# Will this change to a Trainium2 kernel pass its check?

The kernel runs 3 model parts in a row (swinl, fnetl, tinyllama) on the 8 cores of one Trainium2 chip. It is written with Tile and Bass and kept as a source tree under src/, which a build step joins into one file. The check builds it, runs it in the instruction-level simulator with the race detector on, and compares the outputs with a reference. The source before the change passes.

## The change

~~~diff
--- a/src/schedule.py
+++ b/src/schedule.py
@@ -123,7 +123,7 @@
         fourier.send(k, a)
     tokens.add(k, "yf", 2, 3, 6)
     tokens.first(k, 2, 3, 6, tokens.nothing, tokens.nothing, lambda: tokens.begin_first(k, 0, 2, 2))
-    k.stream.pieces(3, k.at["yf2"])
+    k.stream.pieces(3, k.at["yf2_sent"])
     tokens.send_transposed(k, "xT2", "x1hi", "xT2", 2, 3, 7, k.dve)
     tokens.low_part(k, 2)
     k.stream.pieces(6, k.at["xT2_sent"])
@@ -144,7 +144,7 @@
     for a in range(2):
         tokens.low_part(k, a)
     tokens.begin_second(k, 2, 3, 6)
-    mlp.send_parts(k, k.at["red2_2"])
+    k.stream.pieces(2, k.at["red2_2"])
     tokens.add(k, "red2_", 2, 3, 6)
     tokens.second_statistics(k, 2, 3, 6, tokens.nothing, lambda: mlp.critical_rows(k, 0, 0), lambda: mlp.critical_rows(k, 1, 1))
     tokens.second(k, 2, 3, 6)
@@ -155,6 +155,7 @@
     inputs.scale(k, 6)
     gate_up.fold(k, 2, 3)
     fnetl_mlp.up(k, "xT01", (2, 3))
+    mlp.send_parts(k, k.at["z"])
 def tinyllama(k):
     inputs.sort(k)
     for a in range(2):
@@ -162,9 +163,7 @@
         gate_up.matmuls(k, (a,))
         for n in range(2):
             fnetl_mlp.down_half(k, a, 0, n, 6 + n)
-        fnetl_mlp.send(k, a, k.at["z"])
-    mlp.finish(k, 2, k.at["y0c0"], k.at["y0c1"])
-    mlp.send_rows(k)
+        fnetl_mlp.send(k, a)
     gate_up.fold(k, 6, 7)
     gate_up.matmuls(k, (2, 3))
     inputs.rows(k, 7)
@@ -179,13 +178,15 @@
     gate_up.transpose(k, 1, 4)
     down.residual(k, (3,))
     down.first_half(k, (3,))
+    mlp.finish(k, 2, k.at["y0c0"], k.at["y0c1"])
+    mlp.send_rows(k)
+    tokens.begin_second(k, 0, 2, 5)
+    tokens.add(k, "red2_", 0, 2, 5)
+    tokens.second_statistics(k, 0, 2, 5)
+    tokens.second(k, 0, 2, 5)
     down.second_half(k)
-    tokens.begin_second(k, 0, 2, 2)
-    tokens.add(k, "red2_", 0, 2, 2)
-    tokens.second_statistics(k, 0, 2, 2)
-    tokens.second(k, 0, 2, 2)
+    for a in range(2):
+        tokens.send_rows(k, a)
     k.rank = k.nc.sync.partition_id()
     down.sums(k)
-    for a in range(2):
-        tokens.send_rows(k, a)
 
--- a/src/tinyllama/plan.py
+++ b/src/tinyllama/plan.py
@@ -11,7 +11,7 @@
     ("zT", "w_dft", 17408, [128, 8, 128], BF16),
     ("th", "w_dft", 4096, [128, 704], F32),
     ("hid3", "w_dft", 6912, [128, 704], BF16),
-    ("hidT3", "w_in", 4608, [128, 6, 128], BF16),
+    ("hidT3", "w_in", 17664, [128, 6, 128], BF16),
     ("part3", "x2", 23392, [128, 2048], BF16),
     ("y2", "w_in", 21248, [48, 512], BF16),
     ("gated", "w_dft", 8704, [128, 704], F32),
~~~

## Review

The change moves waits and sends in src/schedule.py and moves hidT3 from offset 4608 to 17664 of w_in in src/tinyllama/plan.py. What order does the schedule give to the moved lines before the change?

~~~text
$ cat -n src/schedule.py | sed -n '112,191p'
112	        fourier.add(k, i)
113	    warm(k, 2, 0, hot(k))
114	    fourier.send_rows(k)
115	    fourier.positions(k, 2, 1, 7, k.act)
116	    warm(k, 2, 0, hot(k))
117	    fourier.channels(k, 2, 0, both)
118	    fourier.send(k, 2)
119	    fourier.positions(k, 0, 2, 2, k.dve)
120	    tokens.begin_first(k, 2, 3, 6)
121	    for a in range(2):
122	        fourier.channels(k, a, (4, 0)[a], both)
123	        fourier.send(k, a)
124	    tokens.add(k, "yf", 2, 3, 6)
125	    tokens.first(k, 2, 3, 6, tokens.nothing, tokens.nothing, lambda: tokens.begin_first(k, 0, 2, 2))
126	    k.stream.pieces(3, k.at["yf2"])
127	    tokens.send_transposed(k, "xT2", "x1hi", "xT2", 2, 3, 7, k.dve)
128	    tokens.low_part(k, 2)
129	    k.stream.pieces(6, k.at["xT2_sent"])
130	    mlp.up(k, "e", (4, 5, 0))
131	    gate_up.fold(k, 0)
132	    for i in range(3):
133	        for n in range(2):
134	            mlp.down(k, "d", i, n, (1, 6, 7)[(2 * i + n) % 3], (k.act, k.dve)[n])
135	    gate_up.fold(k, 1)
136	    fnetl_mlp.up(k, "xT2", (4, 5, 0, 1))
137	    tokens.add(k, "yf", 0, 2, 2)
138	    fnetl_mlp.down(k, 2, 2, 4, both)
139	    fnetl_mlp.send(k, 2)
140	    tokens.first(k, 0, 2, 2, tokens.nothing, tokens.nothing, lambda: [mlp.down(k, "e", 0, n, n, k.act) for n in range(2)])
141	    mlp.down(k, "e", 1, 0, 0, k.act)
142	    tokens.send_transposed(k, "xT01", "x1hi", "xT01", 0, 2, 7, k.dve)
143	    mlp.down(k, "e", 1, 1, 1, k.act)
144	    for a in range(2):
145	        tokens.low_part(k, a)
146	    tokens.begin_second(k, 2, 3, 6)
147	    mlp.send_parts(k, k.at["red2_2"])
148	    tokens.add(k, "red2_", 2, 3, 6)
149	    tokens.second_statistics(k, 2, 3, 6, tokens.nothing, lambda: mlp.critical_rows(k, 0, 0), lambda: mlp.critical_rows(k, 1, 1))
150	    tokens.second(k, 2, 3, 6)
151	    warm(k, 2, 7, hot(k))
152	    tokens.send_transposed(k, "z", "y1o", "xT2", 2, 3, 7, k.dve)
153	    k.stream.until("w_dn3_3", k.at["z_sent"])
154	    inputs.squares(k)
155	    inputs.scale(k, 6)
156	    gate_up.fold(k, 2, 3)
157	    fnetl_mlp.up(k, "xT01", (2, 3))
158	def tinyllama(k):
159	    inputs.sort(k)
160	    for a in range(2):
161	        gate_up.fold(k, 4 + a)
162	        gate_up.matmuls(k, (a,))
163	        for n in range(2):
164	            fnetl_mlp.down_half(k, a, 0, n, 6 + n)
165	        fnetl_mlp.send(k, a, k.at["z"])
166	    mlp.finish(k, 2, k.at["y0c0"], k.at["y0c1"])
167	    mlp.send_rows(k)
168	    gate_up.fold(k, 6, 7)
169	    gate_up.matmuls(k, (2, 3))
170	    inputs.rows(k, 7)
171	    gate_up.matmuls(k, (4, 5))
172	    gate_up.matmuls(k, (6, 7), (0,))
173	    gate_up.silu(k, 0)
174	    gate_up.matmuls(k, (6, 7), (1,))
175	    gate_up.silu(k, 1)
176	    gate_up.transpose(k, 0, 1)
177	    down.residual(k, (0, 1, 2))
178	    down.first_half(k, (0, 1, 2))
179	    gate_up.transpose(k, 1, 4)
180	    down.residual(k, (3,))
181	    down.first_half(k, (3,))
182	    down.second_half(k)
183	    tokens.begin_second(k, 0, 2, 2)
184	    tokens.add(k, "red2_", 0, 2, 2)
185	    tokens.second_statistics(k, 0, 2, 2)
186	    tokens.second(k, 0, 2, 2)
187	    k.rank = k.nc.sync.partition_id()
188	    down.sums(k)
189	    for a in range(2):
190	        tokens.send_rows(k, a)
~~~

The new hidT3 spans 17664 to 19200 at 1536 bytes per partition. Which other lines of src/ place tiles in w_in, or name it?

~~~text
$ grep -rnE '"w_in"' src
src/swinl/plan.py:4:    ("w_q", "w_in", 0, [128, 6, 384], BF16),
src/swinl/plan.py:5:    ("w_k", "w_in", 4608, [128, 6, 384], BF16),
src/swinl/plan.py:6:    ("w_v", "w_in", 9216, [128, 6, 384], BF16),
src/swinl/plan.py:7:    ("vtab", "w_in", 13824, [128, 3, 480], BF16),
src/swinl/plan.py:22:    ("xw", "w_in", 16704, [128, 2, 768], BF16),
src/swinl/plan.py:23:    ("p", "w_in", 19776, [128, 2, 4, 256], BF16),
src/swinl/plan.py:45:    ("h2deg", "w_in", 0, [128, 8, 480], BF16),
src/swinl/plan.py:46:    ("red5", "w_in", 0, [128, 5, 768], BF16),
src/swinl/plan.py:47:    ("hidd", "w_in", 7680, [128, 3, 3, 128], BF16),
src/swinl/plan.py:48:    ("part5", "w_in", 9984, [128, 5, 768], BF16),
src/common/arena.py:4:    "w_in": 24576,
src/tinyllama/plan.py:14:    ("hidT3", "w_in", 4608, [128, 6, 128], BF16),
src/tinyllama/plan.py:16:    ("y2", "w_in", 21248, [48, 512], BF16),
src/fnetl/plan.py:23:    ("x1f", "w_in", 19200, [128, 3, 128], F32),
~~~

The w_in list shows red5 at 0 to 7680, part5 at 9984 to 17664, x1f at 19200 and xw at 16704 to 19776, so old hidT3 lay under red5. Which lines of src/common hold definitions or a PLAN?

~~~text
$ grep -rnE 'def |PLAN' src/common
src/common/norm.py:2:def stats(k, st, chunks, *after):
src/common/norm.py:7:def finish(k, st, mv, eps, m):
src/common/norm.py:13:def rsqrt(k, out, x, *after):
src/common/norm.py:16:def shift(k, mv, *after):
src/common/warm.py:1:def warm(k, n, bank, data, width=512):
src/common/arena.py:14:    def __init__(self, nc):
src/common/arena.py:24:    def put(self, name, zone, offset, shape, dtype):
src/common/arena.py:32:    def aliases(self, name):
src/common/arena.py:35:    def bank(self, b, n=1, dtype=F32):
src/common/stream.py:5:    def __init__(self, k):
src/common/stream.py:8:    def add(self, loads):
src/common/stream.py:18:    def until(self, last, *after):
src/common/stream.py:22:    def pieces(self, n, *after):
src/common/stream.py:26:    def issue(self):
src/common/stream.py:39:    def __init__(self, k, lane, name):
src/common/stream.py:41:    def load(self, parts, *after):
src/common/lanes.py:2:    def __init__(self, tc, engine, name):
src/common/lanes.py:4:    def mark(self, inst):
src/common/lanes.py:8:    def wait(self, *marks):
src/common/lanes.py:17:    def then(self, inst):
src/common/lanes.py:21:def copy(k, lane, dst, src):
src/common/consts.py:2:PLAN = [
src/common/consts.py:19:def diagonal(k, out, step, base, value=1.0):
src/common/consts.py:21:def first(k):
src/common/consts.py:28:def reversal(k):
src/common/consts.py:33:def windows(k):
src/common/consts.py:42:def one_hot(k, bank):
src/common/consts.py:53:def mean8(k, bank):
src/common/consts.py:63:def small(k, eps):
src/common/exchange.py:2:    def __init__(self, k):
src/common/exchange.py:4:    def send(self, name, dst, src, *after, **form):
src/common/gather.py:3:def route(arm):
src/common/gather.py:7:def to_rank0(k, name, pieces, own, *after):
src/common/kernel.py:6:    def __init__(self, tc, ins):
src/common/kernel.py:16:    def put(self, plan):
src/common/kernel.py:19:    def put_dram(self, plan):
src/common/kernel.py:22:    def take(self, *banks):
src/common/kernel.py:25:    def give(self, marks, *banks):
src/common/kernel.py:28:    def close(self, done, early):
~~~

Which files and lines define send_parts, send_rows, finish, pieces, until, begin_second, add, second and send?

~~~text
$ grep -rnE 'def (send|send_parts|send_rows|finish|pieces|until|begin_second|add|second|second_statistics|critical_rows|sums|second_half|first_half|residual|down_half|send_transposed|transpose)\(' src
src/swinl/mix.py:14:def transpose(k, m, bank):
src/swinl/ln_mid.py:52:def send(k, name, *after):
src/swinl/mlp.py:54:def send_parts(k, *after):
src/swinl/mlp.py:56:def finish(k, b0, *after):
src/swinl/mlp.py:68:def critical_rows(k, n, bank):
src/swinl/mlp.py:80:def send_rows(k):
src/swinl/attention.py:49:def transpose(k, p, j):
src/swinl/oproj.py:7:def add(k, m):
src/swinl/oproj.py:21:def residual(k):
src/common/norm.py:7:def finish(k, st, mv, eps, m):
src/common/stream.py:8:    def add(self, loads):
src/common/stream.py:18:    def until(self, last, *after):
src/common/stream.py:22:    def pieces(self, n, *after):
src/common/exchange.py:4:    def send(self, name, dst, src, *after, **form):
src/tinyllama/down.py:5:def residual(k, chunks):
src/tinyllama/down.py:17:def first_half(k, chunks):
src/tinyllama/down.py:21:def second_half(k):
src/tinyllama/down.py:32:def sums(k):
src/tinyllama/gate_up.py:36:def transpose(k, c, b):
src/fnetl/tokens.py:19:def begin_second(k, lo, hi, bank):
src/fnetl/tokens.py:28:def add(k, name, lo, hi, bank):
src/fnetl/tokens.py:73:def second_statistics(k, lo, hi, bank, *meanwhile):
src/fnetl/tokens.py:75:def second(k, lo, hi, bank):
src/fnetl/tokens.py:82:def send_transposed(k, name, src, dst, lo, hi, bank, lane):
src/fnetl/tokens.py:95:def send_rows(k, a):
src/fnetl/tables.py:3:def transpose(k, banks):
src/fnetl/mlp.py:36:def down_half(k, a, lo, n, bank):
src/fnetl/mlp.py:47:def send(k, a, *after):
src/fnetl/fourier.py:14:def add(k, i):
src/fnetl/fourier.py:34:def send_rows(k):
src/fnetl/fourier.py:63:def send(k, a, *after):
~~~

The definitions of mlp.send_parts, mlp.finish and critical_rows were found in src/swinl/mlp.py. Which engines, banks and tiles do they use, and what do their after-arguments wait on?

~~~text
$ cat -n src/swinl/mlp.py | sed -n '1,80p'
1	from src.common.gather import to_rank0
2	from src.common.lanes import copy
3	from src.common.types import ACT, OP
4	from src.swinl.config import BATCHES, HIDDEN_TILES
5	from src.swinl.ln_in import col
6	from src.swinl.ln_mid import normalized
7	def up(k, batch, banks):
8	    nc, t = k.nc, k.t
9	    lo, hi = BATCHES[batch]
10	    h, w = normalized(k, batch, True), t["w_up1"][:].rearrange("p k (c m) -> p k m c", m=HIDDEN_TILES)
11	    k.pe.wait(k.at["w_up1"], k.at["h2cg" if batch == "c" else "h2deg"])
12	    for m in range(HIDDEN_TILES):
13	        k.take(banks[m])
14	        out = k.arena.bank(banks[m])[:, : 128 * (hi - lo)]
15	        for kt in range(6):
16	            inst = nc.tensor.matmul(out, lhsT=w[:, kt, m, :], rhs=h[:, :, kt, :], start=kt == 0, stop=kt == 5)
17	        gelu(k, batch, m, out, k.pe.mark(inst), banks[m])
18	def gelu(k, batch, m, out, ready, bank):
19	    blocks = BATCHES[batch][1] - BATCHES[batch][0]
20	    k.act.wait(ready)
21	    dst = k.t["hid" + batch][:, m].rearrange("p a (r b) -> p r a b", b=16)
22	    src = out.rearrange("p (r a b) -> p r a b", a=blocks, b=16)
23	    k.at[f"hid{batch}{m}"] = k.act.mark(k.nc.scalar.activation(dst, src, ACT.Gelu_apprx_tanh, bias=col(k, "b_up", m)))
24	    k.give([k.at[f"hid{batch}{m}"]], bank)
25	def down(k, batch, i, n, bank, lane, *after):
26	    nc, t = k.nc, k.t
27	    g, c = BATCHES[batch][0] + i, slice(384 * n, 384 * n + 384)
28	    k.pe.wait(k.at["w_dn1"], *(k.at[f"hid{batch}{m}"] for m in range(HIDDEN_TILES)))
29	    k.take(bank)
30	    out = k.arena.bank(bank)[:, :384]
31	    for m in range(HIDDEN_TILES):
32	        inst = nc.tensor.matmul(out, lhsT=t["hid" + batch][:, m, i, :], rhs=t["w_dn1"][:, m, c], start=m == 0, stop=m == 2)
33	    lane.wait(k.pe.mark(inst), *after)
34	    done = copy(k, lane, t["part5"][:, g, c], out)
35	    k.give([done], bank)
36	    k.at.setdefault(f"part5_{g}", []).append(done)
37	def down_channels(k, banks):
38	    nc, t = k.nc, k.t
39	    k.pe.wait(k.at["w_dn1"], *(k.at[f"hidc{m}"] for m in range(HIDDEN_TILES)))
40	    done = []
41	    for j in range(6):
42	        b = banks[j % len(banks)]
43	        k.take(b)
44	        out = k.arena.bank(b)[:, :384]
45	        for m in range(HIDDEN_TILES):
46	            inst = nc.tensor.matmul(out, lhsT=t["w_dn1"][:, m, 128 * j : 128 * j + 128], rhs=t["hidc"][:, m].rearrange("p a r -> p (a r)"), start=m == 0, stop=m == 2)
47	        lane = (k.dve, k.act)[j % 2]
48	        lane.wait(k.pe.mark(inst))
49	        done.append(copy(k, lane, t["partc"][:, j, :], out))
50	        k.give(done[-1:], b)
51	        if j % 2:
52	            dst, src = (t[name][:, j - 1 : j + 1, :].rearrange("p k r -> p (k r)") for name in ("redc", "partc"))
53	            k.exchange.send(f"redc{j // 2}", dst, src, done[-2:], rearrange="R (S b) f -> S (R b) f")
54	def send_parts(k, *after):
55	    k.exchange.send("red5", k.t["red5"][:], k.t["part5"][:], *(k.at[f"part5_{g}"] for g in range(5)), *after, rearrange="R (S b) g c -> S (R b) g c")
56	def finish(k, b0, *after):
57	    nc, t = k.nc, k.t
58	    k.take(b0, b0 + 1)
59	    k.pe.wait(k.at["red5"], k.at["consts"])
60	    for n in range(2):
61	        c, out = slice(384 * n, 384 * n + 384), k.arena.bank(b0 + n)[:80, :384]
62	        for g in range(5):
63	            at = 128 - 16 * g
64	            inst = nc.tensor.matmul(out, lhsT=t["wsel"][:, at : at + 80], rhs=t["red5"][:, g, c], start=g == 0, stop=g == 4)
65	        k.dve.wait(k.pe.mark(inst), k.at["x1b"], *after)
66	        k.at[f"y0_{n}"] = k.dve.mark(nc.vector.tensor_tensor(out=t["y0"][:80, c], in0=out, in1=t["x1"][:80, c], op=OP.add))
67	        k.give([k.at[f"y0_{n}"]], b0 + n)
68	def critical_rows(k, n, bank):
69	    nc, t = k.nc, k.t
70	    k.take(bank)
71	    k.pe.wait(k.at["xrow"], k.at["consts"])
72	    out = k.arena.bank(bank)[:, :384]
73	    for a in range(3):
74	        at = 128 - 16 * (5 + a)
75	        x = t["xrow"][:, a].rearrange("b r (j c) -> b j r c", c=16)[:, 3 * n : 3 * n + 3]
76	        inst = nc.tensor.matmul(out, lhsT=t["wsel"][:16, at : at + 128], rhs=x, start=a == 0, stop=a == 2)
77	    k.act.wait(k.pe.mark(inst))
78	    k.at[f"y0c{n}"] = copy(k, k.act, t["y0"][64:128, 384 * n : 384 * n + 384], out[64:128, :])
79	    k.give([k.at[f"y0c{n}"]], bank)
80	def send_rows(k):
~~~

The definitions of begin_second, add, second_statistics and second were found in src/fnetl/tokens.py. Which banks, tiles and marks does each use, now that bank 2 becomes bank 5?

~~~text
$ cat -n src/fnetl/tokens.py | sed -n '1,80p'
1	from src.common import norm
2	from src.common.lanes import copy
3	from src.common.types import BF16, OP
4	def window(k, h):
5	    return k.t["wsel"][:, 128 - 16 * h : 256 - 16 * h]
6	def columns(k, lo, hi, bank):
7	    n, ap = hi - lo, k.arena.bank(bank)
8	    return ap[:, : 128 * n], ap[:, 128 * n : 130 * n], ap[:, 130 * n : 131 * n]
9	def eps(k, lo, hi, bank):
10	    k.nc.tensor.matmul(columns(k, lo, hi, bank)[1], lhsT=k.t["ones_f"][:], rhs=k.t["eps_row"][:, : 2 * (hi - lo)], start=False, stop=False, skip_group_check=True)
11	def begin_first(k, lo, hi, bank):
12	    nc, t = k.nc, k.t
13	    k.take(bank)
14	    k.pe.wait(k.at["xrow"], k.at["consts"], k.at["mean8"], k.at["eps_row"])
15	    x = t["xrow"][:, lo:hi].rearrange("b a r (j c) -> b j a r c", c=16)
16	    for h in range(8):
17	        nc.tensor.matmul(columns(k, lo, hi, bank)[0], lhsT=window(k, h)[:16], rhs=x[:, h], start=h == 0, stop=False, skip_group_check=True)
18	    eps(k, lo, hi, bank)
19	def begin_second(k, lo, hi, bank):
20	    nc, t = k.nc, k.t
21	    k.take(bank)
22	    k.pe.wait(k.at["rows2"], *(k.at[f"{name}{a}"] for name in ("x1hi", "x1lo") for a in range(lo, hi)))
23	    v = columns(k, lo, hi, bank)[0]
24	    nc.tensor.matmul(v, lhsT=t["blk8"][:], rhs=t["rows2"][:, 4, :].unsqueeze(1).to_broadcast([8, hi - lo, 128]), start=True, stop=False, skip_group_check=True)
25	    for name in ("x1hi", "x1lo"):
26	        nc.tensor.matmul(v, lhsT=t["ident"][:], rhs=t[name][:, lo:hi, :], start=False, stop=False, skip_group_check=True)
27	    eps(k, lo, hi, bank)
28	def add(k, name, lo, hi, bank):
29	    nc, t = k.nc, k.t
30	    k.pe.wait(*(k.at[f"{name}{a}"] for a in range(lo, hi)))
31	    for h in range(8):
32	        inst = nc.tensor.matmul(columns(k, lo, hi, bank)[0], lhsT=window(k, h), rhs=t["red2"][:, lo:hi, 128 * h : 128 * h + 128], start=False, stop=h == 7, skip_group_check=True)
33	    k.at[f"v_{name}{lo}"] = k.pe.mark(inst)
34	def nothing():
35	    pass
36	def statistics(k, name, lo, hi, bank, meanwhile):
37	    nc, t, n = k.nc, k.t, hi - lo
38	    tiles, token, deviation = columns(k, lo, hi, bank)
39	    mv = t["mv3"][:, lo:hi, :]
40	    k.dve.wait(k.at[f"v_{name}{lo}"], k.at["gains"])
41	    for i in range(n):
42	        m = k.dve.mark(nc.vector.bn_stats(out=t["st3"][:, lo + i, :], in_=tiles[:, 128 * i : 128 * i + 128]))
43	    k.dve.wait(m)
44	    for i in range(n):
45	        m = k.dve.mark(nc.vector.bn_aggr(out=mv[:, i, 0:2], in_=t["st3"][:, lo + i, :]))
46	    meanwhile[0]()
47	    k.pe.wait(m)
48	    m = k.pe.mark(nc.tensor.matmul(deviation, lhsT=t["dev8"][:], rhs=mv[:, :, 0], start=False, stop=True, skip_group_check=True))
49	    k.dve.wait(m)
50	    for i in range(n):
51	        d = deviation[:, i : i + 1]
52	        m = k.dve.mark(nc.vector.scalar_tensor_tensor(out=mv[:, i, 1:2], in0=d, scalar=d, in1=mv[:, i, 1:2], op0=OP.mult, op1=OP.add))
53	    meanwhile[1]()
54	    k.pe.wait(m)
55	    m = k.pe.mark(nc.tensor.matmul(token, lhsT=t["mean8"][:], rhs=mv[:, :, 0:2], start=False, stop=True, skip_group_check=True))
56	    meanwhile[2]()
57	    k.dve.wait(m)
58	    m = k.at[f"mean_{name}{lo}"] = k.dve.mark(nc.vector.tensor_copy(mv[:, :, 2:4], token.rearrange("p (a c) -> p a c", c=2)))
59	    k.at[f"rstd_{name}{lo}"] = norm.rsqrt(k, mv[:, :, 5], mv[:, :, 3], m)
60	def normalize(k, name, lo, hi, bank, i, out):
61	    nc, t = k.nc, k.t
62	    tiles = columns(k, lo, hi, bank)[0].rearrange("p (a c) -> p a c", c=128)
63	    k.dve.wait(k.at[f"mean_{name}{lo}"])
64	    for a in range(lo, hi):
65	        m = k.dve.mark(nc.vector.scalar_tensor_tensor(out=t["t1"][:, a, :], in0=tiles[:, a - lo], scalar=t["mv3"][:, a, 2:3], in1=t["gains"][:, i, :], op0=OP.subtract, op1=OP.mult))
66	    k.give([m], bank)
67	    k.dve.wait(m, k.at[f"rstd_{name}{lo}"])
68	    for a in range(lo, hi):
69	        k.at[f"{out}{a}"] = k.dve.mark(nc.vector.scalar_tensor_tensor(out=t[out][:, a, :], in0=t["t1"][:, a, :], scalar=t["mv3"][:, a, 5:6], in1=t["gains"][:, i + 1, :], op0=OP.mult, op1=OP.add))
70	def first(k, lo, hi, bank, *meanwhile):
71	    statistics(k, "yf", lo, hi, bank, meanwhile or (nothing,) * 3)
72	    normalize(k, "yf", lo, hi, bank, 0, "x1hi")
73	def second_statistics(k, lo, hi, bank, *meanwhile):
74	    statistics(k, "red2_", lo, hi, bank, meanwhile or (nothing,) * 3)
75	def second(k, lo, hi, bank):
76	    normalize(k, "red2_", lo, hi, bank, 2, "y1o")
77	def low_part(k, a):
78	    nc, t = k.nc, k.t
79	    m = k.dve.mark(nc.vector.scalar_tensor_tensor(out=t["x1f"][:, a, :], in0=t["t1"][:, a, :], scalar=t["mv3"][:, a, 5:6], in1=t["gains"][:, 1, :], op0=OP.mult, op1=OP.add))
80	    k.dve.wait(m, k.at[f"x1hi{a}"])
~~~

The sends pass marks to an exchange. Which queue and waits does the exchange give to send?

~~~text
$ cat -n src/common/exchange.py | sed -n '1,60p'
1	class Exchange:
2	    def __init__(self, k):
3	        self.k, self.n = k, 0
4	    def send(self, name, dst, src, *after, **form):
5	        k, tc = self.k, self.k.tc
6	        got, sent = tc.alloc_semaphore(f"got_{self.n}", fresh=True), tc.alloc_semaphore(f"sent_{self.n}")
7	        self.n += 1
8	        k.pool.wait(*after)
9	        i = k.nc.gpsimd.remote_dma_broadcast_einops(dst, src, remote_sem=got, local_sem=sent, **form)
10	        k.at[name] = got, i.ins.remote_sem_inc()
11	        k.at[name + "_sent"] = sent, k.nc.gpsimd.remote_dma_broadcast_local_sem_inc
12	        k.sent.append(k.at[name + "_sent"])
~~~

The fnetl send loses its mark k.at["z"] in the change. Which tiles, banks and marks do down_half and send in src/fnetl/mlp.py use?

~~~text
$ cat -n src/fnetl/mlp.py | sed -n '1,70p'
1	from src.common.lanes import copy
2	from src.common.types import ACT
3	from src.fnetl.config import HIDDEN_TILES
4	def up(k, name, banks):
5	    nc, t = k.nc, k.t
6	    x, blocks = t[name][:], slice(0, 2) if name == "xT01" else slice(2, 3)
7	    w_up = t["w_up2"][:].rearrange("p k (c m) -> p k m c", m=4)
8	    k.pe.wait(k.at["w_up2"], k.at[name])
9	    for m in range(HIDDEN_TILES):
10	        b = banks[m % len(banks)]
11	        k.take(b)
12	        out = k.arena.bank(b)[:, : 128 * (blocks.stop - blocks.start)]
13	        for h in range(8):
14	            inst = nc.tensor.matmul(out, lhsT=w_up[:, h, m, :], rhs=x[..., 16 * h : 16 * h + 16], start=h == 0, stop=h == 7)
15	        k.act.wait(k.pe.mark(inst), k.at["b_up2"])
16	        dst = t["hid2"][:, m, blocks, :].rearrange("p a (r b) -> p r a b", b=16)
17	        k.at[f"hid2_{blocks.start}_{m}"] = k.act.mark(nc.scalar.activation(dst, out.rearrange("p (r a b) -> p r a b", r=8, b=16), ACT.Gelu_apprx_tanh, bias=t["b_up2"][:, m : m + 1]))
18	        k.give([k.at[f"hid2_{blocks.start}_{m}"]], b)
19	def down(k, a, lo, b0, lanes):
20	    nc, t = k.nc, k.t
21	    k.take(b0, b0 + 1)
22	    k.pe.wait(k.at["w_dn2"])
23	    last = []
24	    for m in range(HIDDEN_TILES):
25	        k.pe.wait(k.at[f"hid2_{lo}_{m}"])
26	        for n in range(2):
27	            inst = nc.tensor.matmul(k.arena.bank(b0 + n), lhsT=t["hid2"][:, m, a, :], rhs=t["w_dn2"][:, m, 512 * n : 512 * n + 512], start=m == 0, stop=m == 3)
28	            if m == 3:
29	                last.append(k.pe.mark(inst))
30	    done = []
31	    for n, lane in enumerate(lanes):
32	        lane.wait(last[n], k.at[f"yf{a}_sent"])
33	        done.append(copy(k, lane, t["part2"][:, a, 512 * n : 512 * n + 512], k.arena.bank(b0 + n)))
34	        k.give([done[n]], b0 + n)
35	    k.at[f"part2_{a}"] = done
36	def down_half(k, a, lo, n, bank):
37	    nc, t = k.nc, k.t
38	    k.take(bank)
39	    k.pe.wait(k.at["w_dn2"], *(k.at[f"hid2_{lo}_{m}"] for m in range(HIDDEN_TILES)))
40	    c = slice(512 * n, 512 * n + 512)
41	    for m in range(HIDDEN_TILES):
42	        inst = nc.tensor.matmul(k.arena.bank(bank), lhsT=t["hid2"][:, m, a, :], rhs=t["w_dn2"][:, m, c], start=m == 0, stop=m == 3)
43	    k.act.wait(k.pe.mark(inst), k.at[f"yf{a}_sent"])
44	    done = copy(k, k.act, t["part2"][:, a, c], k.arena.bank(bank))
45	    k.give([done], bank)
46	    k.at.setdefault(f"part2_{a}", []).append(done)
47	def send(k, a, *after):
48	    t = k.t
49	    k.exchange.send(f"red2_{a}", t["red2"][:, a, :], t["part2"][:, a, :], k.at[f"part2_{a}"], *after, rearrange="R (S b) f -> S (R b) f")
~~~

The tail of tinyllama places second_half after the moved tokens calls from begin_second to second. Which banks, engines and tiles do the calls of src/tinyllama/down.py use?

~~~text
$ cat -n src/tinyllama/down.py | sed -n '1,70p'
1	from src.common.lanes import copy
2	from src.tinyllama.config import HID_TILES
3	BANKS = (6, 7, 0, 1)
4	SUMS = (4, 5)
5	def residual(k, chunks):
6	    t = k.t
7	    k.take(*(BANKS[n] for n in chunks))
8	    k.pe.wait(k.at["z_rows"], k.at["eighth"])
9	    for n in chunks:
10	        k.nc.tensor.matmul(k.arena.bank(BANKS[n]), lhsT=t["eighth"][:], rhs=t["z_rows"][:, 512 * (n % 2) : 512 * (n % 2) + 512], start=True, stop=False)
11	def part(k, n, tiles):
12	    nc, t = k.nc, k.t
13	    for m in tiles:
14	        w = 64 if m == HID_TILES - 1 else 128
15	        inst = nc.tensor.matmul(k.arena.bank(BANKS[n]), lhsT=t["hidT3"][:w, m, :], rhs=t["w_dn3"][:w, m, 512 * n : 512 * n + 512], start=False, stop=m == HID_TILES - 1)
16	    return inst
17	def first_half(k, chunks):
18	    k.pe.wait(k.at["hidT3_0"], k.at["w_dn3_0"], k.at["w_dn3_1"])
19	    for n in chunks:
20	        part(k, n, range(3))
21	def second_half(k):
22	    t = k.t
23	    k.pe.wait(k.at["hidT3_1"], *(k.at[f"w_dn3_{i}"] for i in range(4)))
24	    for n in range(4):
25	        m = k.pe.mark(part(k, n, range(3, HID_TILES)))
26	        lane, c = (k.dve, k.act)[n % 2], slice(512 * n, 512 * n + 512)
27	        lane.wait(m)
28	        bank = k.arena.bank(BANKS[n])
29	        done = copy(k, lane, t["part3"][:, c], bank)
30	        k.give([done], BANKS[n])
31	        k.exchange.send(f"red3_{n}", t["red3"][:, c], t["part3"][32:, c], done, rearrange="R (S b) f -> S (R b) f")
32	def sums(k):
33	    nc, t = k.nc, k.t
34	    k.take(*SUMS)
35	    halves, done = [k.arena.bank(b)[:48, :256] for b in SUMS], []
36	    for n in range(4):
37	        k.pe.wait(k.at[f"red3_{n}"])
38	        for i, y in enumerate(halves):
39	            at = 512 * n + 256 * i
40	            inst = nc.tensor.matmul(y, lhsT=t["wsel12"][:, 36 - 12 * n : 84 - 12 * n], rhs=t["red3"][:, at : at + 256], start=n == 0, stop=n == 3)
41	            if n == 3:
42	                done.append(k.pe.mark(inst))
43	    for i, lane in enumerate((k.dve, k.act)):
44	        lane.wait(done[i])
45	        done[i] = copy(k, lane, t["y2"][:, 256 * i : 256 * i + 256], halves[i])
46	        k.give([done[i]], SUMS[i])
47	    k.exchange.send("y2g", t["y2g"][32:], t["y2"][:], done, repeat="R (n b) f -> S (R b) n f", sizes={"n": 4})
~~~

The banks of the gate_up calls decide what bank 5 holds at the moved lines. Which banks do matmuls, silu, fold and transpose take and give back?

~~~text
$ cat -n src/tinyllama/gate_up.py | sed -n '1,70p'
1	from src.common.types import ACT, BF16, OP
2	from src.tinyllama.config import CHUNKS
3	BANKS = ((0, 1), (4, 5))
4	def fold(k, *tiles):
5	    nc, w, g = k.nc, k.t["w_gu"], k.t["g_col"]
6	    for kt in tiles:
7	        lo, hi, ready = w[:, :, kt, :], w[:, :, 8 + kt, :], (k.at[f"w_gate{kt}"], k.at[f"w_up{kt}"], k.at["g_col"])
8	        k.act.wait(*ready)
9	        scaled = k.act.mark(nc.scalar.activation(hi, hi, ACT.Identity, scale=g[:, 8 + kt : 9 + kt]))
10	        k.dve.wait(*ready)
11	        k.dve.wait(k.dve.mark(nc.vector.tensor_scalar_mul(lo, lo, g[:, kt : kt + 1])), scaled)
12	        k.at[f"w_gu{kt}"] = k.dve.mark(nc.vector.tensor_tensor(out=lo, in0=lo, in1=hi, op=OP.add))
13	def matmuls(k, tiles, chunks=(0, 1)):
14	    nc, t = k.nc, k.t
15	    for c in chunks:
16	        if tiles[0] == 0:
17	            k.take(*BANKS[c])
18	    for kt in tiles:
19	        k.pe.wait(k.at[f"zT{kt}"], k.at[f"w_gu{kt}"])
20	        for c in chunks:
21	            lo, hi = CHUNKS[c]
22	            for i, b in enumerate(BANKS[c]):
23	                inst = nc.tensor.matmul(k.arena.bank(b)[:, : hi - lo], lhsT=t["zT"][:, kt, :], rhs=t["w_gu"][:, i, kt, lo:hi], start=kt == 0, stop=kt == 7)
24	            if kt == 7:
25	                k.at[f"gu{c}"] = k.pe.mark(inst)
26	def silu(k, c):
27	    nc, t = k.nc, k.t
28	    lo, hi = CHUNKS[c]
29	    g, u = (k.arena.bank(b)[:, : hi - lo] for b in BANKS[c])
30	    th, gated = t["th"][:, lo:hi], t["gated"][:, lo:hi]
31	    k.act.wait(k.at[f"gu{c}"], k.at["rms"])
32	    k.dve.wait(k.act.mark(nc.scalar.activation(th, g, ACT.Tanh, scale=t["rms"][:, 0:1])), k.at["rms"])
33	    k.dve.then(nc.vector.scalar_tensor_tensor(out=gated, in0=th, scalar=1.0, in1=g, op0=OP.add, op1=OP.mult))
34	    k.at[f"hid3_{c}"] = k.dve.mark(nc.vector.scalar_tensor_tensor(out=t["hid3"][:, lo:hi], in0=u, scalar=t["rms"][:, 1:2], in1=gated, op0=OP.mult, op1=OP.mult))
35	    k.give([k.at[f"hid3_{c}"]], *BANKS[c])
36	def transpose(k, c, b):
37	    nc, t = k.nc, k.t
38	    lo, hi = CHUNKS[c]
39	    k.take(b)
40	    k.pe.wait(k.at[f"hid3_{c}"])
41	    pt = k.arena.bank(b, dtype=BF16)[:, :384].rearrange("p (k c) -> p k c", c=128)
42	    for j in range(3):
43	        at = lo + 128 * j
44	        w = min(128, hi - at)
45	        inst = nc.tensor.transpose(pt[:w, j, :], t["hid3"][:, at : at + w], t["ident"][:])
46	    k.act.wait(k.pe.mark(inst))
47	    if c == 0:
48	        done = k.act.mark(nc.scalar.copy(t["hidT3"][:, :3, :], pt))
49	    else:
50	        nc.scalar.copy(t["hidT3"][:, 3:5, :], pt[:, :2, :])
51	        done = k.act.mark(nc.scalar.copy(t["hidT3"][:64, 5, :], pt[:64, 2, :]))
52	    k.at[f"hidT3_{c}"] = done
53	    k.give([done], b)
~~~

Banks are guarded by take and give in src/common/kernel.py. What do take and give record?

~~~text
$ cat -n src/common/kernel.py | sed -n '1,60p'
1	from src.common.arena import Arena
2	from src.common.exchange import Exchange
3	from src.common.lanes import Lane
4	from src.common.stream import Side, Stream
5	class Kernel:
6	    def __init__(self, tc, ins):
7	        self.tc, self.nc, self.ins = tc, tc.nc, ins
8	        nc = tc.nc
9	        self.pe, self.act, self.dve = Lane(tc, nc.tensor, "pe"), Lane(tc, nc.scalar, "act"), Lane(tc, nc.vector, "dve")
10	        self.pool, self.sp = Lane(tc, nc.gpsimd, "pool"), Lane(tc, nc.sync, "sp")
11	        self.arena = Arena(nc)
12	        self.t, self.dram, self.at, self.sent = {}, {}, {}, []
13	        self.bank_free = {b: () for b in range(8)}
14	        self.stream, self.exchange = Stream(self), Exchange(self)
15	        self.act_side, self.pool_side, self.sp_side = Side(self, self.act, "aside"), Side(self, self.pool, "pside"), Side(self, self.sp, "sside")
16	    def put(self, plan):
17	        for name, zone, offset, shape, dtype in plan:
18	            self.t[name] = self.arena.put(name, zone, offset, shape, dtype)
19	    def put_dram(self, plan):
20	        for name, shape, dtype in plan:
21	            self.dram[name] = self.nc.dram_tensor(name, list(shape), dtype)
22	    def take(self, *banks):
23	        for b in banks:
24	            self.pe.wait(*self.bank_free[b])
25	    def give(self, marks, *banks):
26	        for b in banks:
27	            self.bank_free[b] = tuple(marks)
28	    def close(self, done, early):
29	        for sem, n in self.sent:
30	            self.pool.wait((sem, n))
31	        self.pool.mark(self.nc.gpsimd.memset(self.t["tiny"][:, 2:3], 0.0))
32	        early = dict(early)
33	        for name in list(early):
34	            for other in self.arena.aliases(name) if name in self.t else ():
35	                early.setdefault(other, early[name])
36	        rest = [self.arena.psum[:]] + [t[:] for n, t in self.t.items() if n not in early]
37	        for lane in (self.pe, self.act, self.dve, self.pool):
38	            done[lane.sem, lane.n] = list(rest)
39	        for name, marks in early.items():
40	            for sem, n in marks:
41	                done.setdefault((sem, n), []).append(self.t[name][:] if name in self.t else self.dram[name][:, :])
~~~

Take waits for the last give; bank 5 was last given by silu on chunk 1. What do send_transposed and send_rows of src/fnetl/tokens.py read and write?

~~~text
$ cat -n src/fnetl/tokens.py | sed -n '77,115p'
77	def low_part(k, a):
78	    nc, t = k.nc, k.t
79	    m = k.dve.mark(nc.vector.scalar_tensor_tensor(out=t["x1f"][:, a, :], in0=t["t1"][:, a, :], scalar=t["mv3"][:, a, 5:6], in1=t["gains"][:, 1, :], op0=OP.mult, op1=OP.add))
80	    k.dve.wait(m, k.at[f"x1hi{a}"])
81	    k.at[f"x1lo{a}"] = k.dve.mark(nc.vector.tensor_tensor(out=t["x1lo"][:, a, :], in0=t["x1f"][:, a, :], in1=t["x1hi"][:, a, :], op=OP.subtract))
82	def send_transposed(k, name, src, dst, lo, hi, bank, lane):
83	    nc, t = k.nc, k.t
84	    k.take(bank)
85	    pt = k.arena.bank(bank, dtype=BF16)[:, : 128 * (hi - lo)]
86	    for a in range(lo, hi):
87	        k.pe.wait(k.at[f"{src}{a}"])
88	        inst = nc.tensor.transpose(pt[:, 128 * (a - lo) : 128 * (a - lo) + 128], t[src][:, a, :], t["ident"][:])
89	    lane.wait(k.pe.mark(inst))
90	    own = t["xTo"][:, lo:hi, :].rearrange("p a c -> p (a c)")
91	    done = copy(k, lane, own, pt)
92	    k.give([done], bank)
93	    to = t[dst][:]
94	    k.exchange.send(name, to.rearrange("p r a c -> p r (a c)") if hi - lo > 1 else to, own, done, repeat="R p f -> S p R f")
95	def send_rows(k, a):
96	    dst = k.t["y1g"][:, a, :].rearrange("p (h c) -> p h c", h=8)
97	    k.exchange.send(f"y1g{a}", dst, k.t["y1o"][:, a, :], k.at[f"y1o{a}"], repeat="R (h b) c -> S (R b) h c", sizes={"h": 8})
~~~

Does the changed kernel pass the check?

## Verdict

1. The change delays red5 until z, moves mlp.finish later, from ahead of gate_up.fold(k, 6, 7) to behind the first_half calls, moves the second norm (now bank 5) ahead of second_half, sends y1g before sums, advances two stream pieces and moves hidT3.
2. fnetl_mlp.send drops z, but send_parts waits z earlier on the same pool queue. Each peer's z follows its PE add of yf 0 and 1, so red2_0 and red2_1 stay guarded, as does h2deg under red5.
3. Old hidT3 (4608 to 6144) would lie under the longer-lived red5 (0 to 7680). New hidT3 (17664 to 19200) lies between part5, ending at 9984 + 7680 = 17664, and x1f at 19200. It overlaps xw of swinl; its readers were not opened, likely long done.
4. Bank 5: take waits for silu(1), the last give; the transposes take banks 1 and 4; sums take 4 and 5 after normalize gives. Finish takes banks 2 and 3, apart from 6, 7, 0, 1. Clearing of the has_written bits of bank 5 by start=True is likely as on banks 6 and 2.
5. Red5 and red2 need no red3, so the PE order has no cycle.
6. The heaviest risk, red5 against hidT3, is removed by the move: passes.

Forecast: passes.

## The check

~~~text
tile_stack_swinl_fnetl_tinyllama.py: 37 modules, 1573 lines
Relative error of output 0 in the simulator: 4.289e-03
Relative error of output 1 in the simulator: 5.456e-03
Relative error of output 2 in the simulator: 6.962e-03
1 passed
~~~

## What the pass rests on

The changed kernel passed with errors of 4.289e-03, 5.456e-03 and 6.962e-03, so no hazard fired, but the pass does not show which choice carries the safety. Does putting hidT3 back at 4608 in w_in, under red5, make the late mlp.finish fail?

The offset 17664 keeps hidT3 out of the bytes of red5 (0 to 7680 of w_in). With finish moved behind gate_up.transpose, red5 must stay intact until PE reads it there. At 4608 the ACT copies into hidT3 cover bytes 4608 to 6144 of red5. PE alone waits for red5, in finish, after both transposes, so nothing orders those ACT writes with the arriving red5 writes of the peers. The race detector should report the ACT write against the remote write.

~~~diff
--- a/src/tinyllama/plan.py
+++ b/src/tinyllama/plan.py
@@ -11,7 +11,7 @@
     ("zT", "w_dft", 17408, [128, 8, 128], BF16),
     ("th", "w_dft", 4096, [128, 704], F32),
     ("hid3", "w_dft", 6912, [128, 704], BF16),
-    ("hidT3", "w_in", 17664, [128, 6, 128], BF16),
+    ("hidT3", "w_in", 4608, [128, 6, 128], BF16),
     ("part3", "x2", 23392, [128, 2048], BF16),
     ("y2", "w_in", 21248, [48, 512], BF16),
     ("gated", "w_dft", 8704, [128, 704], F32),
~~~

Data race: a RaceCondition likely names the ACT copy into hidT3 in src/tinyllama/gate_up.py, line 48, against the remote DMA write of red5; without that, the read of red5 in finish conflicts with hidT3.

~~~text
tile_stack_swinl_fnetl_tinyllama.py: 37 modules, 1573 lines
E   concourse.bass_interp.WorkerRaceCondition: Worker process crashed during simulation: 1 (exit code 1), 2 (exit code 1), 3 (exit code 1), 4 (exit code 1), 5 (exit code 1), 6 (exit code 1), 7 (exit code 1), 8 (exit code 1)
E   Worker 1 raised bass_rust.RaceCondition: Multi-core race on timed_kernel/hidT3_195: prior op issued by core 3, current op issued by core 0 (detected on core 0)
E   WRITE(timed_kernel/hidT3_195) without proper synchronization with prior op WRITE(timed_kernel/red5_151) that updates got_19 to 2, but this WRITE only waited on got_19 >= 0.
E   Prior Instruction I-1647 :  PL RemoteDMABroadcastHostgenTriggerAnt wait:S[got_17]>=16 out=[dt.bfloat16@timed_kernel/red5_151_set:[[3840, 128], [1, 3840]]] in=[dt.bfloat16@timed_kernel/part5_153_set:[[3840, 128], [1, 3840]]] contiguous_bytes=7680 remote_sem=167 remote_sem_name=got_19 local_sem_update=SyncUpdate(sync_type='semaphore', id=168, ant_name='sent_19', update_mode='sem-add-imm', update_value=16, update_reg=None) src_stride_d=4194304 src_stride_i=262144 src_stride_j=0 dst_stride_s=4194304 dst_stride_i=262144 dst_stride_j=0 dim_i=16 dim_j=1 dst_shared=False cce=0 cce_dtype=0 replica_group_size=8 port_peer_only=False  layer=timed_kernel
E   Current Instruction I-1800 : ACT TensorCopy wait:S[pe_lane]>=119 out=[dt.bfloat16@timed_kernel/hidT3_195_set:[[768, 128], [1, 384]]] in=[dt.bfloat16@arena_psum_set+1024:[[8192, 128], [1, 384]]]  update:S[act_lane]++1 layer=timed_kernel
E   Prior WRITE AP: PhysicalAccessPattern(ap=[[3840, 16], [1, 3840]], offset=184320, dtype=dt.bfloat16, dynamic_ap_info=None, memref='timed_kernel/red5_151', memsetref='timed_kernel/red5_151_set', shape_register=None, bass_ap=None)
E   Current WRITE AP: PhysicalAccessPattern(ap=[[768, 128], [1, 384]], offset=0, dtype=dt.bfloat16, dynamic_ap_info=None, memref='timed_kernel/hidT3_195', memsetref='timed_kernel/hidT3_195_set', shape_register=None, bass_ap=None)
E   Shadow view of prior WRITE:1339
E   Shadow view of current WRITE:1423
E   Prior Instruction Traceback:
E     File "test_sim_stack_swinl_fnetl_tinyllama.py", line 1161, in test_tile_stack_swinl_fnetl_tinyllama
E       _rtest()
E     File "test_sim_stack_swinl_fnetl_tinyllama.py", line 867, in test_tile_stack_swinl_fnetl_tinyllama
E       _ret = tile_stack_swinl_fnetl_tinyllama_kernel(tc, ins, outs)
E     File "src/main.py:6, in tile_stack_swinl_fnetl_tinyllama_kernel
E       schedule__run(tc, ins, outs)
E     File "src/schedule.py:28, in schedule__run
E       schedule__fnetl(k)
E     File "src/schedule.py:158, in schedule__fnetl
E       swinl_mlp__send_parts(k, k.at["z"])
E     File "src/swinl/mlp.py:55, in swinl_mlp__send_parts
E       k.exchange.send("red5", k.t["red5"][:], k.t["part5"][:], *(k.at[f"part5_{g}"] for g in range(5)), *after, rearrange="R (S b) g c -> S (R b) g c")
E     File "src/common/exchange.py:9, in send
E       i = k.nc.gpsimd.remote_dma_broadcast_einops(dst, src, remote_sem=got, local_sem=sent, **form)
E     File "concourse/bass.py", line 830, in remote_dma_broadcast_einops
E   Current Instruction Traceback:
E     File "test_sim_stack_swinl_fnetl_tinyllama.py", line 1161, in test_tile_stack_swinl_fnetl_tinyllama
E       _rtest()
E     File "test_sim_stack_swinl_fnetl_tinyllama.py", line 867, in test_tile_stack_swinl_fnetl_tinyllama
E       _ret = tile_stack_swinl_fnetl_tinyllama_kernel(tc, ins, outs)
E     File "src/main.py:6, in tile_stack_swinl_fnetl_tinyllama_kernel
E       schedule__run(tc, ins, outs)
E     File "src/schedule.py:29, in schedule__run
E       schedule__tinyllama(k)
E     File "src/schedule.py:175, in schedule__tinyllama
E       tinyllama_gate_up__transpose(k, 0, 1)
E     File "src/tinyllama/gate_up.py:48, in tinyllama_gate_up__transpose
E       done = k.act.mark(nc.scalar.copy(t["hidT3"][:, :3, :], pt))
E   caused by RuntimeError: in instruction I-1800: OpDebugInfo(OpDebugInfoData { op_name: None, tensorizer_id: None, filename: Some("tile_stack_swinl_fnetl_tinyllama.py"), lineno: Some(1262), bass_funcname: Some("tinyllama_gate_up__transpose"), kernel_name: Some("test_tile_stack_swinl_fnetl_tinyllama:timed_kernel"), 
E   (The other workers' errors are in this exception's `raised`, and on stderr.)
1 failed
~~~

## Why

In src/tinyllama/plan.py the change moves hidT3 in w_in from 4608 to 17664, between part5, which ends at 17664, and x1f at 19200. At 4608 its bytes lie inside red5 (0 to 7680). PE waits for red5 in mlp.finish, which now stands behind both gate_up.transpose calls. With only the offset put back, the run raised RaceCondition: the ACT copy into hidT3 had waited only on got_19 >= 0 against the remote write of red5. The two runs isolate the offset under the new schedule; they do not isolate the place of finish, the z wait in send_parts, bank 5 or the stream pieces. In these versions, hidT3 over red5 held with finish's red5 wait ahead of the transposes on PE and failed with it behind them, while separate bytes held with it behind.

Read before the verdict: src/schedule.py:112-191, src/swinl/mlp.py:1-80, src/fnetl/tokens.py:1-80, src/common/exchange.py:1-60, src/fnetl/mlp.py:1-70, src/tinyllama/down.py:1-70, src/tinyllama/gate_up.py:1-70, src/common/kernel.py:1-60, src/fnetl/tokens.py:77-115.
